# Will this change to a Trainium2 kernel pass its check?

The kernel runs 3 model parts in a row (dcn, ernie, nllbd) on the 8 cores of one Trainium2 chip. It is written with Tile and Bass and kept as a source tree under src/, which a build step joins into one file. The check builds it, runs it in the instruction-level simulator with the race detector on, and compares the outputs with a reference. The source before the change passes.

## The change

~~~diff
--- a/src/ernie/attention.py
+++ b/src/ernie/attention.py
@@ -23,10 +23,13 @@
                 st.mm(ps[:, lo:b1], st.consts.ident[:], mask[:, lo - masked:b1 - masked], False, True)
         softmax.negated_max(st, self.top, ps[:, :keys])
         softmax.exps(st, ps[:, :keys], self.probs[:, :keys], self.sum, self.top)
+        self.done = st.lanes.tau
+    def normalized(self):
+        keys = self.keys
+        self.st.nc.vector.reciprocal(out=self.inv, in_=self.sum)
+        self.st.nc.vector.tensor_scalar(out=self.probs[:, :keys], in0=self.probs[:, :keys], scalar1=self.inv, scalar2=None, op0=ALU.mult)
     def turned(self, tp, pt):
         st, nc, keys, rows = self.st, self.st.nc, self.keys, slice(self.rt * P, (self.rt + 1) * P)
-        nc.vector.reciprocal(out=self.inv, in_=self.sum)
-        nc.vector.tensor_scalar(out=self.probs[:, :keys], in0=self.probs[:, :keys], scalar1=self.inv, scalar2=None, op0=ALU.mult)
         for k in range(-(-keys // P)):
             w = min(P, keys - k * P)
             st.turn(tp[:w, k, :], self.probs[:, k * P:k * P + w])
@@ -43,17 +46,20 @@
             tile = Tile(st, ph, j, rt, count)
             tile.scores(score_tile(count))
             count += 1
-            yield None
             if before:
+                yield max(0, before.done - st.lanes.t)
                 pt = yield from finish(st, ph, before, pt, banks)
             before = tile
-    yield None
+    yield max(0, before.done - st.lanes.t)
     yield from finish(st, ph, before, pt, banks)
 def finish(st, ph, tile, pt, banks):
     nc, kvall, j = st.nc, st.t["ernie.kvall"], tile.j
     if tile.rt == 0:
         pt = st.arena.sb(f"ernie.pt{j % 2}")
     key_tiles = -(-tile.keys // P)
+    st.lanes.tau = tile.done
+    tile.normalized()
+    yield None
     tile.turned(banks.take([P, key_tiles, P], BF, "pt"), pt)
     yield 0
     if tile.rt == TILES - 1:
--- a/src/ernie/mlp.py
+++ b/src/ernie/mlp.py
@@ -2,7 +2,6 @@
 from src.common.config import ACT, ALU, BLOCK, CORES, F32, HT, P, PAIRS, QUARTER, tile_cols
 from src.ernie.config import HID, PHASES
 from src.ernie.enter import inverse_rms
-from src.ernie.oproj import send_h
 FT = 2 * HT
 def gate_up(st, j, banks, rows_banks):
     nc, sb = st.nc, st.arena.sb
@@ -12,8 +11,6 @@
     yield "w:ernie_w_up"
     yield f"hall{j}"
     rows = None
-    if 0 < j < PHASES["b"][-1]:
-        send_h(st, j + 1)
     for n in range(HID):
         ps = banks.take([P, 2, QUARTER], F32, "mlp")
         for k in range(FT):
--- a/src/ernie/oproj.py
+++ b/src/ernie/oproj.py
@@ -44,8 +44,8 @@
     by_quarter = lambda x: x.rearrange("p n (j i) -> p n j i", i=BLOCK)
     nc.vector.tensor_tensor(out=h[:].rearrange("p j n i -> p n j i"), in0=by_quarter(xm[:]), op=ALU.mult,
                             in1=ps[:].rearrange("p (j i) -> p j i", i=BLOCK).unsqueeze(1).to_broadcast([P, HT, t // BLOCK, BLOCK]))
-    send_h(st, 1)
-def send_h(st, j):
-    h = st.t["ernie.hb"][:, j - 1, :, :]
-    st.lanes.later(1500, lambda: st.ex.to_all(st.t[f"ernie.hall{j}"][:], h, f"hall{j}", repeat="R p n f -> S p R n f"))
+    yield None
+    for i, j in enumerate(PHASES["b"]):
+        st.ex.to_all(st.t[f"ernie.hall{j}"][:], h[:, i, :, :], f"hall{j}", repeat="R p n f -> S p R n f")
+        yield 2000
 
--- a/src/schedule.py
+++ b/src/schedule.py
@@ -29,7 +29,8 @@
     st.pair, st.side = st.pid // 2, st.pid % 2
     st.lanes = Lanes()
     st.nc = nc = Timed(nc, st.lanes)
-    st.lanes.patience = dict.fromkeys(("xgbp", "stbp", "kvb", "mixb0", "mixb1", "mixb2", "msbp", "hall1", "hall2", "hall3", "parts1", "parts2", "parts3"), 8000)
+    st.lanes.patience = dict.fromkeys(("xgbp", "stbp", "kvb", "mixb0", "mixb1", "mixb2", "msbp"), 8000)
+    st.lanes.patience |= dict.fromkeys(("hall1", "hall2", "hall3", "parts1", "parts2", "parts3"), 3000)
     y0 = nc.dram_tensor("y0_staged", [1024, D], BF)[:, :]
     y1 = nc.dram_tensor("y1_staged", [768, D], BF)[:, :]
     with tc.sbuf_pool(name="arena", bufs=1) as sbuf, tc.psum_pool(name="banks", bufs=1) as psum, tc.manual_schedule():
@@ -102,7 +103,7 @@
     yield from enter.enter(st, side, "b")
     yield from qkv.qkv(st, "b", ((2, 288), (3, 0), (0, 0), (1, 0), (2, 0)), [range(0, 3), range(3, 6), range(6, 8)], side)
     st.lanes.signal("qkv")
-    yield "handed"
+    yield "y.3"
     yield from qkv.keys(st, "b", side)
     yield from attention.attention(st, "b", lambda i: st.arena.ps(i % 2 * 2, [128, 1024], qkv.F32, "s"), side)
     st.lanes.signal("attended")
@@ -113,7 +114,7 @@
     st.stream.add("qkv", nllbd.LOADS)
     memory.start(st)
     st.stream.run()
-    yield "attended"
+    yield "mem"
     st.stream.add("end", nllbd.LOADS)
     st.stream.run()
 def stores(st, y0):
~~~

## Review

The diff changes the yields "handed" to "y.3" and "attended" to "mem" in src/schedule.py and the patience table. What do the generators around those yields wait on, and which signals bear the names "handed", "y.3", "mem" and "attended"?

~~~text
$ cat -n src/schedule.py | sed -n '20,99p'
20	from src.nllbd.config import VECTORS as NLLBD_VECTORS
21	ORDER = ["first", "start", dcn.STAGE, "qkv", "attn", "end", "last"]
22	LOADS = [*dcn.LOADS, *ernie.LOADS, *nllbd.LOADS]
23	SHARED = [*dcn.SHARED, *ernie.SHARED, *nllbd.SHARED]
24	BUFFERS = [*consts.BUFFERS, *rsqrt.BUFFERS, *dcn.BUFFERS, *ernie.BUFFERS, *nllbd.BUFFERS, *SHARED, *(load.buffer for load in LOADS)]
25	SLOTS = dcn.SLOTS + ernie.SLOTS + nllbd.SLOTS
26	def run(st):
27	    tc, nc = st.tc, st.nc
28	    st.pid = nc.partition_id()
29	    st.pair, st.side = st.pid // 2, st.pid % 2
30	    st.lanes = Lanes()
31	    st.nc = nc = Timed(nc, st.lanes)
32	    st.lanes.patience = dict.fromkeys(("xgbp", "stbp", "kvb", "mixb0", "mixb1", "mixb2", "msbp", "hall1", "hall2", "hall3", "parts1", "parts2", "parts3"), 8000)
33	    y0 = nc.dram_tensor("y0_staged", [1024, D], BF)[:, :]
34	    y1 = nc.dram_tensor("y1_staged", [768, D], BF)[:, :]
35	    with tc.sbuf_pool(name="arena", bufs=1) as sbuf, tc.psum_pool(name="banks", bufs=1) as psum, tc.manual_schedule():
36	        st.arena = Arena(tc, sbuf, psum, BUFFERS, ORDER)
37	        st.stream = Stream(st)
38	        st.consts = Consts(st)
39	        load.start(st)
40	        loads(st)
41	        shared = []
42	        for name, *_ in SHARED:
43	            st.t[name] = st.arena.sb(name)
44	            shared.append(st.t[name])
45	        nllbd.reuse(st)
46	        with exchange.open_exchange(tc, [*shared, y0, y1], SLOTS, st.lanes) as ex:
47	            st.ex = ex
48	            first(st)
49	            lanes(st, y0, y1)
50	            st.lanes.run()
51	            print("LANES", int(st.lanes.t), sorted((int(v), k) for k, v in st.lanes.events.items()))
52	def loads(st):
53	    DCN_VECTORS.load(st, st.nc.scalar)
54	    tables.start(st)
55	    ERNIE_VECTORS.load(st, st.nc.scalar)
56	    NLLBD_VECTORS.load(st, st.nc.scalar)
57	    st.stream.add("start", dcn.LOADS)
58	    st.stream.run()
59	    st.stream.add("start", ernie.LOADS)
60	    st.stream.run()
61	    ffn.start(st)
62	def first(st):
63	    warm_up(st, 7, 36)
64	    rsqrt.constants(st)
65	    nllbd_attention.start(st)
66	    load.turn(st, Banks(st.arena, (0, 1)))
67	    st.lanes.t = st.lanes.tau = 12000
68	def lanes(st, y0, y1):
69	    bank = lambda *b: Banks(st.arena, b)
70	    st.lanes.add(1, cross.lane(st, bank(0, 1), bank(6, 7)))
71	    st.lanes.add(2, deep.lane(st, bank(2, 3, 4, 5)))
72	    st.lanes.add(3, tables.lane(st, bank(6, 7)))
73	    st.lanes.add(2, dcn_out.lane(st, bank(4), y0))
74	    st.lanes.add(1, urgent(st, bank(5, 6, 7), y1))
75	    st.lanes.add(3, steady(st, bank(0, 1, 2, 3), bank(4), y1))
76	    st.lanes.add(0, later_loads(st))
77	    st.lanes.add(4, memory.lane(st, bank(4)))
78	    st.lanes.add(2, fold.lane(st, bank(4)))
79	    st.lanes.add(6, stores(st, y0))
80	    for ph, js in PHASES.items():
81	        for j in js:
82	            st.lanes.add(5, ernie_out.lane(st, ph, j, bank(4), y1, st.outs[1]))
83	def urgent(st, banks, y1):
84	    yield "y"
85	    yield from enter.enter(st, banks, "a")
86	    yield from qkv.qkv(st, "a", ((6, 0), (6, 64), (5, 0)), [range(8)], Banks(st.arena, (7,)))
87	    yield from qkv.keys(st, "a", banks)
88	    yield from attention.attention(st, "a", lambda i: banks.take([128, 512], qkv.F32, "s"), banks)
89	    yield from oproj.oproj(st, "a", banks, banks)
90	    yield from mlp.mlp(st, "a", banks, Banks(st.arena, (4,)))
91	    st.lanes.signal("handed")
92	    small, wide = Banks(st.arena, (5,)), Banks(st.arena, (6, 7))
93	    yield from nllbd_attention.self_attention(st, small, wide)
94	    yield from ffn.project(st, wide, small, 1, "o", lambda: [st.t["nllbd.mix1"][:]], "mix1")
95	    yield from nllbd_attention.cross_attention(st, small, wide, 6)
96	    yield from ffn.project(st, wide, small, 2, "co", lambda: [st.t["nllbd.mix2"][:]], "mix2")
97	    yield from ffn.up(st, small, wide)
98	    yield from ffn.project(st, wide, small, 3, "down", lambda: [st.t["nllbd.hid"][:, k, :] for k in range(4)], "hid")
99	    yield from ffn.store(st, wide, st.outs[2])
~~~

Lines 83 to 91 show "handed" signalled by urgent after mlp "a", which runs with urgent's banks 5, 6 and 7 and with Banks (4,) for its rows; its later stages use banks 5, 6 and 7. The "y.3", "mem" and "attended" sides were not shown. What stands after the changed yields of steady and later_loads?

~~~text
$ cat -n src/schedule.py | sed -n '98,150p'
98	    yield from ffn.project(st, wide, small, 3, "down", lambda: [st.t["nllbd.hid"][:, k, :] for k in range(4)], "hid")
99	    yield from ffn.store(st, wide, st.outs[2])
100	def steady(st, main, side, y1):
101	    yield "shared"
102	    yield from enter.enter(st, side, "b")
103	    yield from qkv.qkv(st, "b", ((2, 288), (3, 0), (0, 0), (1, 0), (2, 0)), [range(0, 3), range(3, 6), range(6, 8)], side)
104	    st.lanes.signal("qkv")
105	    yield "handed"
106	    yield from qkv.keys(st, "b", side)
107	    yield from attention.attention(st, "b", lambda i: st.arena.ps(i % 2 * 2, [128, 1024], qkv.F32, "s"), side)
108	    st.lanes.signal("attended")
109	    yield from oproj.oproj(st, "b", main, side)
110	    yield from mlp.mlp(st, "b", main, side)
111	def later_loads(st):
112	    yield "y"
113	    st.stream.add("qkv", nllbd.LOADS)
114	    memory.start(st)
115	    st.stream.run()
116	    yield "attended"
117	    st.stream.add("end", nllbd.LOADS)
118	    st.stream.run()
119	def stores(st, y0):
120	    yield "y0"
121	    by_engine = lambda x: x.rearrange("(e r) d -> e (r d)", e=8)
122	    st.nc.sync.dma_start(out=by_engine(st.outs[0][:, :]), in_=by_engine(y0), cond=st.pid == 0)
~~~

The waits in the first part of src/schedule.py are names yielded by lanes. Following from the diff hunk, where across src/ are the events "y.3", "mem", "attended" and "handed" signalled?

~~~text
$ grep -rnE 'signal\(|"y\.|yield f?"|"mem"|"attended"' src
src/ernie/tables.py:35:    yield "x3"
src/ernie/mlp.py:12:    yield "w:ernie_w_up"
src/ernie/mlp.py:13:    yield f"hall{j}"
src/ernie/mlp.py:28:    yield "msall"
src/ernie/mlp.py:48:    yield "w:ernie_w_down"
src/ernie/mlp.py:69:    yield f"parts{j}"
src/ernie/mlp.py:78:    st.lanes.signal(f"y{ph}{j}")
src/ernie/qkv.py:23:    yield "w:ernie_w_q"
src/ernie/qkv.py:26:            yield f"xg{ph}p"
src/ernie/qkv.py:42:    yield f"st{ph}p"
src/ernie/qkv.py:62:        st.lanes.signal("shared")
src/ernie/qkv.py:96:    yield f"kv{ph}"
src/ernie/out.py:4:    yield f"y{ph}{j}"
src/ernie/oproj.py:16:    yield "w:ernie_w_o"
src/ernie/oproj.py:39:    yield "msbp"
src/nllbd/fold.py:5:    yield "shared"
src/nllbd/fold.py:13:            yield f"w:nllbd_w_{name}"
src/nllbd/fold.py:28:        st.lanes.signal(f"fold{which}")
src/nllbd/memory.py:16:    yield "shared"
src/nllbd/memory.py:22:        yield f"w:nllbd.memn{m}"
src/nllbd/memory.py:23:        ps = banks.take([P, FT, P], BF, "mem")
src/nllbd/memory.py:28:    yield "w:nllbd_w_cv"
src/nllbd/memory.py:41:    st.lanes.signal("mem")
src/nllbd/attention.py:15:    yield "xin"
src/nllbd/attention.py:20:    yield "folda"
src/nllbd/attention.py:47:    yield "foldc"
src/nllbd/attention.py:59:    yield "mem"
src/nllbd/attention.py:70:    yield f"y.{i}"
src/nllbd/attention.py:102:    st.lanes.signal(event)
src/nllbd/ffn.py:23:    yield f"parts.{i}"
src/nllbd/ffn.py:28:    st.ex.to_all(st.t[f"nllbd.y{i}"], y[:], f"y.{i}", repeat="R p f -> S p R f")
src/nllbd/ffn.py:32:    yield "foldm"
src/nllbd/ffn.py:51:    st.lanes.signal("hid")
src/nllbd/ffn.py:54:    yield "y.3"
src/schedule.py:84:    yield "y"
src/schedule.py:91:    st.lanes.signal("handed")
src/schedule.py:101:    yield "shared"
src/schedule.py:104:    st.lanes.signal("qkv")
src/schedule.py:105:    yield "handed"
src/schedule.py:108:    st.lanes.signal("attended")
(55 lines in all)
~~~

"mem" is signalled at src/nllbd/memory.py:41, "y.3" is an exchange event awaited also at src/nllbd/ffn.py:54, and "attended" is signalled after attention "b" at src/schedule.py:108. Following the "end" loads at src/schedule.py:117, where is "end" placed in the arena and in the load plans?

~~~text
$ grep -rnE '"end"|"attn"|"qkv"|"last"|ORDER|after=' src
src/ernie/plan.py:6:    Load("ernie_w_k", 8, E, "start", "attn"),
src/ernie/plan.py:7:    Load("ernie_w_v", 8, E, "start", "attn"),
src/ernie/plan.py:8:    Load("ernie_w_q", 8, HEADS * E, "start", "attn"),
src/ernie/plan.py:9:    Load("ernie_w_o", K_O, HALF, "start", "attn", tiled=True),
src/ernie/plan.py:10:    Load("ernie_w_gate", 8, HID * P, "start", "end", halves="both"),
src/ernie/plan.py:11:    Load("ernie_w_up", 8, HID * P, "start", "end", halves="both"),
src/ernie/plan.py:12:    Load("ernie_w_down", HID, 2 * HALF, "start", "end", halves=""),
src/ernie/plan.py:19:        (f"ernie.xg{ph}", (P, HT, t), BF, "qkv", "attn"),
src/ernie/plan.py:20:        (f"ernie.st{ph}", (BLOCK, n), F32, "qkv", "attn"),
src/ernie/plan.py:21:        (f"ernie.col{ph}", (BLOCK, 3, 4), F32, "qkv", "end"),
src/ernie/plan.py:22:        (f"ernie.diag{ph}", (BLOCK, 4, BLOCK), F32, "qkv", "end"),
src/ernie/plan.py:23:        (f"ernie.csr{ph}", (P, 4, t), BF, "qkv", "attn"),
src/ernie/plan.py:24:        *((f"ernie.r{ph}{i}", (P, t * 8 if ph == "a" else 432), BF, "qkv", "attn") for i in range(3)),
src/ernie/plan.py:25:        (f"ernie.q{ph}", (P, n, HEADS, BLOCK), BF, "qkv", "attn"),
src/ernie/plan.py:26:        (f"ernie.k{ph}", (P, t), BF, "qkv", "attn"),
src/ernie/plan.py:27:        (f"ernie.kv{ph}", (BLOCK, n, 2 * E), BF, "qkv", "attn"),
src/ernie/plan.py:28:        (f"ernie.mix{ph}", (P, n, HEADS, BLOCK), BF, "attn", "end"),
src/ernie/plan.py:29:        (f"ernie.x2{ph}", (P, HT, t), BF, "attn", "end"),
src/ernie/plan.py:30:        (f"ernie.xm{ph}", (P, HT, t), BF, "attn", "end"),
src/ernie/plan.py:31:        (f"ernie.ms{ph}", (BLOCK, n), F32, "attn", "end"),
src/ernie/plan.py:32:        (f"ernie.h{ph}", (P, n, HT, BLOCK), BF, "attn", "end"),
src/ernie/plan.py:33:        (f"ernie.y{ph}", (P, HT, t), BF, "attn", "end"),
src/ernie/plan.py:38:        (f"ernie.xg{ph}p", (P, HT, t), BF, "start", "end"), (f"ernie.st{ph}p", (BLOCK, n), F32, "start", "end"),
src/ernie/plan.py:39:        (f"ernie.mix{ph}p", (P, n, HEADS, BLOCK), BF, "start", "end"),
src/ernie/plan.py:45:    ("ernie.cs", (P, 4, TOKENS), F32, "start", "attn"),
src/ernie/plan.py:46:    ("ernie.swap", (P, P), BF, "start", "attn"),
src/ernie/plan.py:49:    ("ernie.mask", (P, 3, QUARTERS, BLOCK), BF, "start", "attn"),
src/ernie/plan.py:50:    ("ernie.junk", (BLOCK, BLOCK), F32, "qkv", "end"),
src/ernie/plan.py:51:    *((f"ernie.p{i}", (P, QUARTERS * 192), BF, "qkv", "attn") for i in range(2)),
src/ernie/plan.py:52:    *((f"ernie.pt{i}", (P, 5 + i, HEADS * BLOCK), BF, "qkv", "attn") for i in range(2)),
src/ernie/plan.py:53:    *small_buffers("ernie", 4, 1, "qkv", "attn"),
src/ernie/plan.py:55:    *((f"ernie.hid{i}", (P, HID, QUARTER), BF, "attn", "end") for i in range(2)),
src/ernie/plan.py:56:    *((f"ernie.th{i}", (P, QUARTER), BF, "attn", "end") for i in range(2)),
src/ernie/plan.py:57:    *((f"ernie.g{i}", (P, 2, QUARTER), F32, "attn", "end") for i in range(2)),
src/ernie/plan.py:58:    *((f"ernie.part{i}", wide, BF, "attn", "end") for i in range(2)),
src/ernie/plan.py:59:    *((f"ernie.nat{j}", (BLOCK, HALF), BF, "end" if j else "attn", "end") for j in range(QUARTERS)),
src/ernie/plan.py:60:    ("ernie.ra", (P, QUARTER), F32, "attn", "end"),
src/ernie/plan.py:61:    ("ernie.kt", (P, QUARTERS * QUARTER), BF, "qkv", "attn"),
src/ernie/plan.py:62:    ("ernie.hand", (P, HT, BLOCK // 2), BF, "attn", "end"),
src/ernie/plan.py:63:] + VECTORS.buffers("start", "end")
(89 lines in all)
~~~

src/ernie/plan.py:6-9 lets ernie_w_k, ernie_w_v, ernie_w_q and ernie_w_o live from "start" to "attn"; the nllbd entries were cut off. Hazards so far: "end" loads over tiles still in use after "mem", exchange order after the send_h removal, attention scratch and PSUM banks across the new yield, and engine order from the "y.3" wait. Which nllbd loads and buffers start at "end"?

~~~text
$ grep -rnE '"end"|"attn"|"last"|Load\(|def reuse|"start"' src/nllbd
src/nllbd/plan.py:6:    *(Load(f"nllbd_w_{w}", FT, P, "qkv", "end", halves="both") for w in ("q", "k", "v", "ck", "cv")),
src/nllbd/plan.py:7:    Load("nllbd_w_o", 1, WIDTH, "qkv", "end", halves=""),
src/nllbd/plan.py:8:    Load("nllbd_w_cq", FT, P, "qkv", "end", halves="both"),
src/nllbd/plan.py:9:    Load("nllbd_w_co", 1, WIDTH, "qkv", "end", halves=""),
src/nllbd/plan.py:10:    Load("nllbd_w_up", FT, UP * P, "end", "end", halves="both"),
src/nllbd/plan.py:11:    Load("nllbd_w_down", UP, WIDTH, "end", "end", halves=""),
src/nllbd/plan.py:14:ALL = ("attn", "end")
src/nllbd/plan.py:16:    *((f"nllbd.memn{i}", (P, WIDTH), BF, "qkv", "end") for i in range(2)),
src/nllbd/plan.py:17:    ("nllbd.memt", (P, FT, MEM), BF, "qkv", "end"),
src/nllbd/plan.py:18:    ("nllbd.ck", (P, 2, MEM), BF, "start", "end"),
src/nllbd/plan.py:20:    ("nllbd.mask", (T, 2, T), BF, "start", "end"),
src/nllbd/plan.py:29:    ("nllbd.k", (P, 2, T), BF, "start", "end"),
src/nllbd/plan.py:36:    *((f"nllbd.part{i}", (P, CORES, T), BF, "end" if i == 3 else "attn", "end") for i in (1, 2, 3)),
src/nllbd/plan.py:37:    ("nllbd.hidr", (P, UP, T), F32, "end", "end"),
src/nllbd/plan.py:38:    ("nllbd.hid", (P, UP, T), BF, "end", "end"),
src/nllbd/plan.py:39:    ("nllbd.brow", (P, len(ROWS)), BF, "start", "end"),
src/nllbd/plan.py:40:    ("nllbd.bown", (P, len(ROWS)), F32, "start", "end"),
src/nllbd/plan.py:41:    ("nllbd.bf", (P, VECTORS.n_cols), BF, "start", "end"),
src/nllbd/plan.py:43:    ("nllbd.nat", (T, WIDTH), BF, "end", "end"),
src/nllbd/plan.py:44:] + VECTORS.buffers("start", "end")
src/nllbd/plan.py:45:SHARED = [("nllbd.xin", (P, CORES, HT, BLOCK // 2), BF, "start", "end")]
src/nllbd/plan.py:49:def reuse(st):
~~~

The stage names of ORDER at src/schedule.py:21 go to Arena at src/schedule.py:36. How does src/common/arena.py turn them into offsets, and is anything but program order made to keep two tenants of the same bytes apart?

~~~text
$ cat -n src/common/arena.py | sed -n '1,80p'
1	import math
2	from concourse import mybir
3	BANKS, BANK_BYTES = 8, 2048
4	SBUF_BYTES = 212_480
5	ALIGN = 64
6	def size_of(shape, dtype):
7	    return -(-math.prod(shape[1:]) * mybir.dt.size(dtype) // ALIGN) * ALIGN
8	def pack(buffers, order):
9	    at = {stage: i for i, stage in enumerate(order)}
10	    spans = [(at[first], at[last], size_of(shape, dtype), name) for name, shape, dtype, first, last in buffers]
11	    placed, offsets = [], {}
12	    for a, b, size, name in sorted(spans, key=lambda s: (s[0] - s[1], -s[2])):
13	        place = 0
14	        for lo, hi in sorted((o, o + n) for x, y, n, o in placed if not (y < a or b < x)):
15	            if place + size <= lo:
16	                break
17	            place = max(place, hi)
18	        placed.append((a, b, size, place))
19	        offsets[name] = place
20	        assert place + size <= SBUF_BYTES, f"SBUF plan: {name} ends at {place + size}"
21	    return offsets
22	class Arena:
23	    def __init__(self, tc, sbuf, psum, buffers, order):
24	        self.tc, self.sbuf, self.psum = tc, sbuf, psum
25	        self.offsets = pack(buffers, order)
26	        self.shapes = {b[0]: (b[1], b[2]) for b in buffers}
27	        self.count = 0
28	    def sb(self, name):
29	        shape, dtype = self.shapes[name]
30	        tag = name.replace(".", "_")
31	        return self.sbuf.tile(list(shape), dtype, name=tag, tag=tag, offset=self.offsets[name])
32	    def ps(self, bank, shape, dtype, name="ps"):
33	        assert math.prod(shape[1:]) * mybir.dt.size(dtype) <= (BANKS - bank) * BANK_BYTES
34	        self.count += 1
35	        tag = f"{name}_{self.count}"
36	        return self.psum.tile(list(shape), dtype, name=tag, tag=tag, offset=bank * BANK_BYTES)
37	class Banks:
38	    def __init__(self, arena, banks):
39	        self.arena, self.banks, self.at = arena, list(banks), 0
40	    def take(self, shape, dtype, name="acc"):
41	        bank = self.banks[self.at % len(self.banks)]
42	        self.at += 1
43	        return self.arena.ps(bank, shape, dtype, name)
~~~

src/common/arena.py:8-21 packs by stage interval, so an "end" tenant may share bytes with anything ending at "attn"; src/nllbd/plan.py:10-11 and 37-38 give nllbd_w_up, nllbd_w_down, nllbd.hidr and nllbd.hid that interval. Following st.stream from src/schedule.py:117, where are Stream and Lanes defined, and where are the loads issued and released?

~~~text
$ grep -rnE 'class |def |arena\.sb|release|\.cuts|patience' src/common
src/common/config.py:15:def tile_cols(n, m, base=0):
src/common/arena.py:6:def size_of(shape, dtype):
src/common/arena.py:8:def pack(buffers, order):
src/common/arena.py:22:class Arena:
src/common/arena.py:23:    def __init__(self, tc, sbuf, psum, buffers, order):
src/common/arena.py:28:    def sb(self, name):
src/common/arena.py:32:    def ps(self, bank, shape, dtype, name="ps"):
src/common/arena.py:37:class Banks:
src/common/arena.py:38:    def __init__(self, arena, banks):
src/common/arena.py:40:    def take(self, shape, dtype, name="acc"):
src/common/colnorm.py:2:def square_sums(st, banks, out, x, scale, junk):
src/common/colnorm.py:9:def rows(st, ps, cols, work):
src/common/stream.py:10:class Load:
src/common/stream.py:19:    def buffer(self):
src/common/stream.py:21:    def dmas(self, st, tile, slices):
src/common/stream.py:38:class Stream:
src/common/stream.py:39:    def __init__(self, st):
src/common/stream.py:42:    def add(self, stage, loads, slices=SPARING):
src/common/stream.py:45:                tile = self.st.t[load.name] = self.st.arena.sb(load.name)
src/common/stream.py:47:    def take(self, name, tile, dmas):
src/common/stream.py:55:    def run(self, window=RING):
src/common/lanes.py:6:class Lanes:
src/common/lanes.py:7:    def __init__(self):
src/common/lanes.py:11:        self.patience = {}
src/common/lanes.py:12:    def add(self, priority, lane):
src/common/lanes.py:15:    def matmul(self, columns, passes=1):
src/common/lanes.py:18:    def work(self, engine, elements):
src/common/lanes.py:23:    def signal(self, event):
src/common/lanes.py:25:    def sent(self, event):
src/common/lanes.py:26:        self.events[event] = self.tau + ARRIVE + self.patience.get(event, 0)
src/common/lanes.py:27:    def later(self, wait, trace):
src/common/lanes.py:28:        def lane():
src/common/lanes.py:33:    def run(self):
src/common/routes.py:4:class Route:
src/common/routes.py:5:    def __init__(self, arm, phys):
src/common/routes.py:10:def to_partner(arm):
src/common/routes.py:12:def to_rank(arm, rank):
src/common/routes.py:15:def rank_of(arm):
src/common/routes.py:17:def pair_arms(tc):
src/common/routes.py:19:def rank_arms(tc):
(85 lines in all)
~~~

src/common/stream.py:42-45 allocates a load's arena tile within add, so the time of the "mem" yield sets the allocation order; releases were not among those lines. From that hit: what do add, take and run do with the new tile, and does a stream call wait for the earlier tenant?

~~~text
$ cat -n src/common/stream.py | sed -n '1,75p'
1	from dataclasses import dataclass
2	from concourse import bass, mybir
3	from src.common.config import BF, P
4	BYTES_PER_NS = 220.0
5	BEGIN = 4000.0
6	RING = 6
7	ALL, SPARING = (slice(0, P),), (slice(0, 108), slice(108, P))
8	DMA_INC = 16
9	@dataclass(frozen=True)
10	class Load:
11	    name: str
12	    k_tiles: int
13	    cols: int
14	    first: str
15	    last: str
16	    halves: str = "own"
17	    tiled: bool = False
18	    @property
19	    def buffer(self):
20	        return (self.name, (P, self.k_tiles, self.cols), BF, self.first, self.last)
21	    def dmas(self, st, tile, slices):
22	        src, out = st.ins[self.name], []
23	        n_half = 2 if self.halves else 1
24	        kt = self.k_tiles // n_half
25	        for h in range(n_half):
26	            rows = src[h * kt * P:(h + 1) * kt * P, :]
27	            if self.halves == "own":
28	                c = st.side if h == 0 else 1 - st.side
29	                rows = src[bass.ds(c * (kt * P), kt * P), :]
30	            to = tile[:, h * kt:(h + 1) * kt, :]
31	            if self.tiled:
32	                rows = rows.rearrange("(k p) c -> p k c", p=P)
33	                out += [(to[s, k, :], rows[s, k, :]) for k in range(kt) for s in slices]
34	            else:
35	                rows = rows.rearrange("(p k) c -> p k c", p=P)
36	                out += [(to[s, :, :], rows[s, :, :]) for s in slices]
37	        return out
38	class Stream:
39	    def __init__(self, st):
40	        self.st, self.t, self.waiting = st, BEGIN, []
41	        self.ring = [st.tc.alloc_semaphore(f"stream{i}") for i in range(RING)]
42	    def add(self, stage, loads, slices=SPARING):
43	        for load in loads:
44	            if load.first == stage:
45	                tile = self.st.t[load.name] = self.st.arena.sb(load.name)
46	                self.take(load.name, tile, load.dmas(self.st, tile, slices))
47	    def take(self, name, tile, dmas):
48	        self.waiting.append((tile, dmas))
49	        for dst, _ in dmas:
50	            n = mybir.dt.size(dst.dtype)
51	            for d in dst.shape:
52	                n *= d
53	            self.t = max(self.t, self.st.lanes.t) + n / BYTES_PER_NS
54	        self.st.lanes.events[f"w:{name}"] = self.t
55	    def run(self, window=RING):
56	        nc, done, i = self.st.nc, {}, 0
57	        with self.st.tc.tile_critical(name="stream", done=done):
58	            for tile, dmas in self.waiting:
59	                reached = {}
60	                for dst, src in dmas:
61	                    sem, turn = self.ring[i % window], i // window
62	                    if turn:
63	                        nc.sync.wait_ge(sem, DMA_INC * turn)
64	                    nc.sync.dma_start(out=dst, in_=src).then_inc(sem, DMA_INC)
65	                    reached[i % window] = DMA_INC * (turn + 1)
66	                    i += 1
67	                for lane, value in reached.items():
68	                    done.setdefault((self.ring[lane], value), []).append(tile)
69	        self.waiting = []
~~~

Stream.add was located at src/common/stream.py:42 and Lanes.run at src/common/lanes.py:33. Following the lane yields of src/schedule.py:105 and 116, in what order does Lanes.run resume a lane on an event, on a number and on None?

~~~text
$ cat -n src/common/lanes.py | sed -n '1,80p'
1	import math
2	PE_GHZ = 1.95
3	ARRIVE = 2700
4	HOP = 100
5	COST = {"dve": (75, 1.04), "act": (190, 0.84)}
6	class Lanes:
7	    def __init__(self):
8	        self.t, self.events, self.lanes, self.count = 0.0, {}, [], 0
9	        self.clock = {"dve": 0.0, "act": 0.0}
10	        self.tau = 0.0
11	        self.patience = {}
12	    def add(self, priority, lane):
13	        self.count += 1
14	        self.lanes.append([priority, self.count, lane, 0.0, 0.0])
15	    def matmul(self, columns, passes=1):
16	        self.t += passes * max(columns / PE_GHZ + 2.5, 27)
17	        self.tau = max(self.tau, self.t + HOP)
18	    def work(self, engine, elements):
19	        fixed, each = COST[engine]
20	        start = max(self.clock[engine], self.tau)
21	        self.clock[engine] = start + fixed + each * elements
22	        self.tau = self.clock[engine] + HOP
23	    def signal(self, event):
24	        self.events[event] = self.tau
25	    def sent(self, event):
26	        self.events[event] = self.tau + ARRIVE + self.patience.get(event, 0)
27	    def later(self, wait, trace):
28	        def lane():
29	            yield wait
30	            trace()
31	        self.add(0, lane())
32	        self.lanes[-1][3] = self.lanes[-1][4] = self.tau
33	    def run(self):
34	        while self.lanes:
35	            ready = [(self.events.get(w, math.inf) if isinstance(w, str) else w, p, i, lane) for p, i, lane, w, _ in self.lanes]
36	            first = min(r for r, *_ in ready)
37	            assert first < math.inf, [w for *_, w, _ in self.lanes]
38	            self.t = max(self.t, first)
39	            _, _, i, lane = min((r for r in ready if r[0] <= self.t), key=lambda r: r[1:3])
40	            entry = next(e for e in self.lanes if e[1] == i)
41	            self.tau = max(entry[4], self.t)
42	            try:
43	                wait = next(lane)
44	                entry[3] = wait if isinstance(wait, str) else self.tau if wait is None else self.t + wait
45	                entry[4] = self.tau
46	            except StopIteration:
47	                self.lanes.remove(entry)
~~~

src/common/stream.py:42-46 allocates with no check of earlier tenants, and src/common/lanes.py:33-45 resumes lanes by event time and priority, so after the change the "mem" yield decides when the "end" loads are added. Following the intervals of src/ernie/plan.py:6-12, which constants and which entries beginning at "start" or "first" size the bottom of the arena?

~~~text
$ grep -rnE '^(HEADS|HT|FT|E|HALF|K_O|HID|T|UP|WIDTH|MEM|TOKENS|BLOCK|QUARTERS?|P|BLOCK, .*|D|CORES|STAGE|ALL|.*, (HID|HEADS|HALF|K_O|UP|T|E|P|D|QUARTER|TOKENS|WIDTH|HT)\b.*) = |^ .*\(.*"(start|first)", ("|STAGE)|n_cols =|self.n_cols' src
src/ernie/config.py:4:HEADS, E = 8, 128
src/ernie/config.py:6:HID = 3
src/ernie/config.py:7:K_O = 16
src/ernie/mlp.py:6:FT = 2 * HT
src/ernie/plan.py:6:    Load("ernie_w_k", 8, E, "start", "attn"),
src/ernie/plan.py:7:    Load("ernie_w_v", 8, E, "start", "attn"),
src/ernie/plan.py:8:    Load("ernie_w_q", 8, HEADS * E, "start", "attn"),
src/ernie/plan.py:9:    Load("ernie_w_o", K_O, HALF, "start", "attn", tiled=True),
src/ernie/plan.py:10:    Load("ernie_w_gate", 8, HID * P, "start", "end", halves="both"),
src/ernie/plan.py:11:    Load("ernie_w_up", 8, HID * P, "start", "end", halves="both"),
src/ernie/plan.py:12:    Load("ernie_w_down", HID, 2 * HALF, "start", "end", halves=""),
src/ernie/plan.py:38:        (f"ernie.xg{ph}p", (P, HT, t), BF, "start", "end"), (f"ernie.st{ph}p", (BLOCK, n), F32, "start", "end"),
src/ernie/plan.py:39:        (f"ernie.mix{ph}p", (P, n, HEADS, BLOCK), BF, "start", "end"),
src/ernie/plan.py:43:    ("ernie.csn", (2 * BLOCK, 2, 2, 64), BF, "start", "dcn"),
src/ernie/plan.py:44:    ("ernie.csx", (2 * BLOCK, 2, 2, E), BF, "start", "dcn"),
src/ernie/plan.py:45:    ("ernie.cs", (P, 4, TOKENS), F32, "start", "attn"),
src/ernie/plan.py:46:    ("ernie.swap", (P, P), BF, "start", "attn"),
src/ernie/plan.py:47:    ("ernie.thr", (P, 3), F32, "start", "dcn"),
src/ernie/plan.py:48:    ("ernie.key", (P, QUARTERS, BLOCK), F32, "start", "dcn"),
src/ernie/plan.py:49:    ("ernie.mask", (P, 3, QUARTERS, BLOCK), BF, "start", "attn"),
src/ernie/plan.py:65:    ("ernie.kvall", (P, 6, 2 * E), BF, "start", "end"),
src/ernie/plan.py:67:    ("ernie.msall", (BLOCK, CORES), F32, "start", "end"), ("ernie.msbp", (BLOCK, 3), F32, "start", "end"),
src/ernie/plan.py:68:    *((f"ernie.hall{j}", wide, BF, "start", "end") for j in range(QUARTERS)),
src/ernie/plan.py:69:    *((f"ernie.parts{j}", wide, BF, "start", "end") for j in range(QUARTERS)),
src/nllbd/config.py:5:FT = 2 * HT
src/nllbd/config.py:6:UP = 4
src/nllbd/plan.py:14:ALL = ("attn", "end")
src/nllbd/plan.py:18:    ("nllbd.ck", (P, 2, MEM), BF, "start", "end"),
src/nllbd/plan.py:20:    ("nllbd.mask", (T, 2, T), BF, "start", "end"),
src/nllbd/plan.py:29:    ("nllbd.k", (P, 2, T), BF, "start", "end"),
src/nllbd/plan.py:39:    ("nllbd.brow", (P, len(ROWS)), BF, "start", "end"),
src/nllbd/plan.py:40:    ("nllbd.bown", (P, len(ROWS)), F32, "start", "end"),
src/nllbd/plan.py:41:    ("nllbd.bf", (P, VECTORS.n_cols), BF, "start", "end"),
src/nllbd/attention.py:6:HEADS = [slice(0, E), slice(E, 2 * E)]
src/dcn/plan.py:4:STAGE = "dcn"
src/dcn/plan.py:6:    Load("dcn_w_c0", 8, HALF, "start", STAGE),
src/dcn/plan.py:7:    Load("dcn_w_d1", 8, 2 * HALF, "start", STAGE),
src/dcn/plan.py:8:    Load("dcn_w_c1", 8, HALF, "start", STAGE),
src/dcn/plan.py:9:    Load("dcn_w_c2", 8, HALF, "start", STAGE),
src/dcn/plan.py:10:    Load("dcn_w_d2", 16, HALF, "start", STAGE),
(64 lines in all)
~~~

src/ernie/config.py:4-7 and src/ernie/plan.py:8-9 give equal sizes of 8*8*128*2 = 16384 bytes for ernie_w_q and 16*HALF*2 for ernie_w_o, both from "start" to "attn"; HALF was not printed. Hazard: hidr and hid could take ernie_w_o before oproj "b". When a tile is placed over a live tile at a given offset, what does Tile do?

~~~text
$ grep -rnE '[Oo]verlap.*(tile|slot|release|offset|wait)|manual_schedule|released? .*(tile|slot|overlap)|(deadlock|cycle).*(tile|release|slot|wait)|used after|after .*release' docs
(library or docs, not printed)
~~~

docs/trainium-docs/programming-models/02-tile.md:48 says hand-placed tiles may overlap, and that the first write of a new tile waits for tiles written earlier there; the rest was cut off. Which uses does that wait cover, and what follows in that page if the older tile, such as ernie_w_o under nllbd.hidr, is read in lines traced later?

~~~text
$ cat -n docs/trainium-docs/programming-models/02-tile.md | sed -n '44,68p'
(library or docs, not printed)
~~~

Line 48 of 02-tile.md says that a tile placed by offset gets its first write only after the last use of every tile that was written on its bytes before; that line does not limit those uses to ones traced earlier. HALF, the persistent base and ffn.up were not read, so the overlap with ernie_w_o is likely, not proven. Does the changed kernel fail by such a cycle?

## Verdict

1. src/schedule.py:105 now waits for "y.3", so attention "b" and oproj "b" are traced after the "y.3" exchange. Line 116 now waits for "mem", so the "end" loads come before them.
2. Before, "attended" (line 108) held those loads back until attention "b" was traced.
3. src/common/arena.py:12-19 packs by stage. ernie_w_q and ernie_w_o end at "attn" (src/ernie/plan.py:8-9); nllbd_w_up, nllbd_w_down, nllbd.hidr and nllbd.hid exist at "end" alone (src/nllbd/plan.py:10-11, 37-38), so sharing is allowed. With span 3 the former sit low; the two loads likely fill ernie_w_q, and hidr and hid likely reach ernie_w_o. HALF and the base were not read.
4. For a tile placed by offset, Tile holds back the first write until the last use of the older tiles on its bytes. oproj "b" likely reads ernie_w_o, after "y.3" in engine order; hidr's write precedes the "y.3" exchange (src/schedule.py:97-98). The write waits for oproj, and oproj stands on the manually ordered tensor engine behind the projection that needs hid. This is a cycle, and it weighs most.
5. Tiles of "qkv" to "attn" that attention "b" likely reads, such as ernie.qb (src/ernie/plan.py:25), may carry a similar risk under the "end" loads.
6. Still open: the order of the hall exchanges once send_h is gone, and the softmax scratch kept across the new yield. Neither was read to the end, and both weigh less.

Forecast: deadlock.

## The check

~~~text
tile_stack_dcn_ernie_nllbd.py: 38 modules, 1676 lines
E   concourse.bass_interp.DeadlockException: Deadlock detected!
E   Tile nllbd_hidr_7092 (needed by I-7094, InstTensorTensor from src/common/timed.py:11) is waiting for a slot of tag 'nllbd_hidr' (without tag= or offset=, a tile's tag is its name) of pool 'arena' (bufs=1); live tiles on the bytes of that tag's free slots: ernie_w_o_252.
E   If tiles on the same bytes must be live at the same time, give one of them other bytes, for example with offset= or a larger ring window.
Core 0 deadlocked waiting for tile slot nllbd_hidr_7092 (space=SB, bytes=196608, tag=Some("nllbd_hidr_arena_102")) in I-7094
(cores stuck: [0]; every core's waits and its program are in check.log)
1 failed
~~~

## Finding the cause

The message names nllbd_hidr waiting on ernie_w_o_252, so the overlap with ernie_w_o is real. Keeping ernie_w_o to "end" would keep hidr off its bytes, and likely put hidr on another tile that ends at "attn". Following keys at src/schedule.py:106, now traced after "y.3", which start-to-attn tiles does qkv read before the wait?

~~~text
$ cat -n src/ernie/qkv.py | sed -n '12,91p'
12	        self.q = [part(place, P, len(heads), t) for place, heads in zip(places[2:], groups)]
13	        self.fresh = set(banks)
14	        self.bank_of = [bank for bank, _ in places]
15	    def first(self, i):
16	        bank = self.bank_of[i]
17	        new = bank in self.fresh
18	        self.fresh.discard(bank)
19	        return new
20	def project(st, ph, sums, groups):
21	    own, other = st.t[f"ernie.xg{ph}"], st.t[f"ernie.xg{ph}p"]
22	    wq, wk, wv = (st.t[f"ernie_w_{n}"] for n in "qkv")
23	    yield "w:ernie_w_q"
24	    for k in range(2 * HT):
25	        if k == HT:
26	            yield f"xg{ph}p"
27	        x = own[:, k, :] if k < HT else other[:, k - HT, :]
28	        last = k == 2 * HT - 1
29	        st.mm(sums.k[:, 0, :], wk[:, k, :], x, sums.first(0), last)
30	        for i in range(sums.v.shape[1]):
31	            st.mm(sums.v[:, i, :], x[:, i * BLOCK:(i + 1) * BLOCK], wv[:, k, :], sums.first(1), last)
32	        for g, (ps, heads) in enumerate(zip(sums.q, groups)):
33	            for i, h in enumerate(heads):
34	                st.mm(ps[:, i, :], wq[:, k, h * E:(h + 1) * E], x, sums.first(2 + g), last)
35	        yield 0
36	def qkv(st, ph, places, groups, side):
37	    nc, sb = st.nc, st.arena.sb
38	    t, js = tokens(ph), PHASES[ph]
39	    t0 = js[0] * BLOCK
40	    sums = Sums(st, ph, places, groups)
41	    yield from project(st, ph, sums, groups)
42	    yield f"st{ph}p"
43	    rcol = inverse_rms(st, ph, st.t[f"ernie.st{ph}"][:], st.t[f"ernie.st{ph}p"][:])
44	    kv = sb(f"ernie.kv{ph}")
45	    for i in range(len(js)):
46	        nc.scalar.activation(out=kv[:, i, E:], in_=sums.v[:, i, :], func=ACT.Copy, scale=rcol[:, i:i + 1])
47	    yield None
48	    rows = side.take([P, t], F32, "rows")
49	    colnorm.rows(st, rows, rcol, sb(f"ernie.diag{ph}"))
50	    csr = sb(f"ernie.csr{ph}")
51	    nc.vector.tensor_tensor(out=csr[:], in0=st.t["ernie.cs"][:, :, t0:t0 + t], in1=rows[:].unsqueeze(1).to_broadcast([P, 4, t]), op=ALU.mult)
52	    k_own, q = sb(f"ernie.k{ph}"), sb(f"ernie.q{ph}")
53	    yield None
54	    yield from rotated(st, ph, k_own[:].unsqueeze(1), sums.k, side, csr[:, 0:2, :])
55	    yield None
56	    ps = side.take([BLOCK, len(js), E], BF, "kt")
57	    for i in range(len(js)):
58	        st.turn(ps[:, i, :], k_own[:, i * BLOCK:(i + 1) * BLOCK])
59	    nc.scalar.copy(out=kv[:, :, :E], in_=ps[:])
60	    share(st, ph, kv)
61	    if ph == "a":
62	        st.lanes.signal("shared")
63	    for ps, heads in zip(sums.q, groups):
64	        out = q[:, :, heads[0]:heads[-1] + 1, :].rearrange("p j h i -> p h j i")
65	        yield from rotated(st, ph, out, ps, side, csr[:, 2:4, :])
66	    st.t[f"ernie.q{ph}"] = q
67	def rotated(st, ph, out, ps, side, table):
68	    nc, n, t = st.nc, ps.shape[1], ps.shape[2]
69	    qb, t1, t2 = (st.arena.sb(f"ernie.r{ph}{i}")[:, :n * t].rearrange("p (h t) -> p h t", h=n) for i in range(3))
70	    nc.scalar.copy(out=qb, in_=ps)
71	    yield None
72	    turned = side.take([P, n, t], F32, "turn")
73	    st.mm(turned[:], st.t["ernie.swap"][:], qb, True, True)
74	    of = lambda i: table[:, i:i + 1, :].to_broadcast([P, n, t])
75	    nc.vector.tensor_tensor(out=t1, in0=qb, in1=of(0), op=ALU.mult)
76	    nc.vector.tensor_tensor(out=t2, in0=turned[:], in1=of(1), op=ALU.mult)
77	    j = dict(j=t // BLOCK)
78	    sum_of = (t1, t2) if len(out.shape) == 3 else (t1.rearrange("p h (j i) -> p h j i", **j), t2.rearrange("p h (j i) -> p h j i", **j))
79	    nc.vector.tensor_tensor(out=out, in0=sum_of[0], in1=sum_of[1], op=ALU.add)
80	    yield 0
81	def share(st, ph, kv):
82	    kvall, js = st.t["ernie.kvall"], PHASES[ph]
83	    split = QUARTER - P
84	    arrive = [kvall[:, 0, :], kvall[:split, 1, :]] if ph == "a" else [kvall[split:, 1, :], kvall[:, 2:, :]]
85	    def pieces(rank):
86	        g, out = rank // 2, []
87	        for n_j, j in enumerate(js):
88	            i, tok = 0, QUARTER * j + BLOCK * g
89	            while i < BLOCK:
90	                n = min(BLOCK - i, (tok // P + 1) * P - tok)
91	                out.append((kv[i:i + n, n_j, :], kvall[tok % P:tok % P + n, tok // P, :]))
~~~

The start-to-attn entries at src/ernie/plan.py:6-9, 45, 46 and 49 were printed; the values of t, n and wide, which size other entries, were not. Which buffers of the ernie plan stay live through "attn", and what sizes decide the neighbour of ernie_w_o?

~~~text
$ cat -n src/ernie/plan.py | sed -n '1,72p'
1	from src.common.config import BF, BLOCK, CORES, F32, HALF, HT, P, QUARTER, QUARTERS, TOKENS
2	from src.common.softmax import small_buffers
3	from src.common.stream import Load
4	from src.ernie.config import E, HEADS, HID, K_O, PHASES, VECTORS
5	LOADS = [
6	    Load("ernie_w_k", 8, E, "start", "attn"),
7	    Load("ernie_w_v", 8, E, "start", "attn"),
8	    Load("ernie_w_q", 8, HEADS * E, "start", "attn"),
9	    Load("ernie_w_o", K_O, HALF, "start", "attn", tiled=True),
10	    Load("ernie_w_gate", 8, HID * P, "start", "end", halves="both"),
11	    Load("ernie_w_up", 8, HID * P, "start", "end", halves="both"),
12	    Load("ernie_w_down", HID, 2 * HALF, "start", "end", halves=""),
13	]
14	def tokens(ph):
15	    return BLOCK * len(PHASES[ph])
16	def per_phase(ph):
17	    n, t = len(PHASES[ph]), tokens(ph)
18	    return [
19	        (f"ernie.xg{ph}", (P, HT, t), BF, "qkv", "attn"),
20	        (f"ernie.st{ph}", (BLOCK, n), F32, "qkv", "attn"),
21	        (f"ernie.col{ph}", (BLOCK, 3, 4), F32, "qkv", "end"),
22	        (f"ernie.diag{ph}", (BLOCK, 4, BLOCK), F32, "qkv", "end"),
23	        (f"ernie.csr{ph}", (P, 4, t), BF, "qkv", "attn"),
24	        *((f"ernie.r{ph}{i}", (P, t * 8 if ph == "a" else 432), BF, "qkv", "attn") for i in range(3)),
25	        (f"ernie.q{ph}", (P, n, HEADS, BLOCK), BF, "qkv", "attn"),
26	        (f"ernie.k{ph}", (P, t), BF, "qkv", "attn"),
27	        (f"ernie.kv{ph}", (BLOCK, n, 2 * E), BF, "qkv", "attn"),
28	        (f"ernie.mix{ph}", (P, n, HEADS, BLOCK), BF, "attn", "end"),
29	        (f"ernie.x2{ph}", (P, HT, t), BF, "attn", "end"),
30	        (f"ernie.xm{ph}", (P, HT, t), BF, "attn", "end"),
31	        (f"ernie.ms{ph}", (BLOCK, n), F32, "attn", "end"),
32	        (f"ernie.h{ph}", (P, n, HT, BLOCK), BF, "attn", "end"),
33	        (f"ernie.y{ph}", (P, HT, t), BF, "attn", "end"),
34	    ]
35	def shared_of(ph):
36	    n, t = len(PHASES[ph]), tokens(ph)
37	    return [
38	        (f"ernie.xg{ph}p", (P, HT, t), BF, "start", "end"), (f"ernie.st{ph}p", (BLOCK, n), F32, "start", "end"),
39	        (f"ernie.mix{ph}p", (P, n, HEADS, BLOCK), BF, "start", "end"),
40	    ]
41	wide = (P, CORES, HT, BLOCK)
42	BUFFERS = [
43	    ("ernie.csn", (2 * BLOCK, 2, 2, 64), BF, "start", "dcn"),
44	    ("ernie.csx", (2 * BLOCK, 2, 2, E), BF, "start", "dcn"),
45	    ("ernie.cs", (P, 4, TOKENS), F32, "start", "attn"),
46	    ("ernie.swap", (P, P), BF, "start", "attn"),
47	    ("ernie.thr", (P, 3), F32, "start", "dcn"),
48	    ("ernie.key", (P, QUARTERS, BLOCK), F32, "start", "dcn"),
49	    ("ernie.mask", (P, 3, QUARTERS, BLOCK), BF, "start", "attn"),
50	    ("ernie.junk", (BLOCK, BLOCK), F32, "qkv", "end"),
51	    *((f"ernie.p{i}", (P, QUARTERS * 192), BF, "qkv", "attn") for i in range(2)),
52	    *((f"ernie.pt{i}", (P, 5 + i, HEADS * BLOCK), BF, "qkv", "attn") for i in range(2)),
53	    *small_buffers("ernie", 4, 1, "qkv", "attn"),
54	    *per_phase("a"), *per_phase("b"),
55	    *((f"ernie.hid{i}", (P, HID, QUARTER), BF, "attn", "end") for i in range(2)),
56	    *((f"ernie.th{i}", (P, QUARTER), BF, "attn", "end") for i in range(2)),
57	    *((f"ernie.g{i}", (P, 2, QUARTER), F32, "attn", "end") for i in range(2)),
58	    *((f"ernie.part{i}", wide, BF, "attn", "end") for i in range(2)),
59	    *((f"ernie.nat{j}", (BLOCK, HALF), BF, "end" if j else "attn", "end") for j in range(QUARTERS)),
60	    ("ernie.ra", (P, QUARTER), F32, "attn", "end"),
61	    ("ernie.kt", (P, QUARTERS * QUARTER), BF, "qkv", "attn"),
62	    ("ernie.hand", (P, HT, BLOCK // 2), BF, "attn", "end"),
63	] + VECTORS.buffers("start", "end")
64	SHARED = [
65	    ("ernie.kvall", (P, 6, 2 * E), BF, "start", "end"),
66	    *shared_of("a"), *shared_of("b"),
67	    ("ernie.msall", (BLOCK, CORES), F32, "start", "end"), ("ernie.msbp", (BLOCK, 3), F32, "start", "end"),
68	    *((f"ernie.hall{j}", wide, BF, "start", "end") for j in range(QUARTERS)),
69	    *((f"ernie.parts{j}", wide, BF, "start", "end") for j in range(QUARTERS)),
70	]
71	SLOTS = 2 * (4 + 2 + 4 + 2 + 8 + 4)
~~~

The message places nllbd_hidr on the bytes of ernie_w_o, and src/nllbd/plan.py:36-43 lists further buffers that begin at "end". What are the shapes and intervals of all buffers of this plan, so that the tenants of the bytes of ernie_w_o can be sized?

~~~text
$ cat -n src/nllbd/plan.py | sed -n '1,60p'
1	from src.common.config import BF, BLOCK, CORES, F32, HT, P
2	from src.common.config import D as WIDTH
3	from src.common.stream import Load
4	from src.nllbd.config import COLUMNS, FT, MEM, ROWS, T, UP, VECTORS
5	LOADS = [
6	    *(Load(f"nllbd_w_{w}", FT, P, "qkv", "end", halves="both") for w in ("q", "k", "v", "ck", "cv")),
7	    Load("nllbd_w_o", 1, WIDTH, "qkv", "end", halves=""),
8	    Load("nllbd_w_cq", FT, P, "qkv", "end", halves="both"),
9	    Load("nllbd_w_co", 1, WIDTH, "qkv", "end", halves=""),
10	    Load("nllbd_w_up", FT, UP * P, "end", "end", halves="both"),
11	    Load("nllbd_w_down", UP, WIDTH, "end", "end", halves=""),
12	]
13	full = (P, FT, T)
14	ALL = ("attn", "end")
15	BUFFERS = [
16	    *((f"nllbd.memn{i}", (P, WIDTH), BF, "qkv", "end") for i in range(2)),
17	    ("nllbd.memt", (P, FT, MEM), BF, "qkv", "end"),
18	    ("nllbd.ck", (P, 2, MEM), BF, "start", "end"),
19	    ("nllbd.cv", (P, MEM // P, P), BF, *ALL),
20	    ("nllbd.mask", (T, 2, T), BF, "start", "end"),
21	    *((f"nllbd.x{i}", full, BF, *ALL) for i in range(2)),
22	    ("nllbd.xc", full, BF, *ALL),
23	    ("nllbd.junk", (T, T), F32, *ALL),
24	    ("nllbd.col", (T, 4), F32, *ALL),
25	    ("nllbd.diag", (T, 1, T), F32, *ALL),
26	    ("nllbd.rows", (P, T), F32, *ALL),
27	    ("nllbd.qk", (P, 2, T), F32, *ALL),
28	    ("nllbd.q", (P, T), BF, *ALL),
29	    ("nllbd.k", (P, 2, T), BF, "start", "end"),
30	    ("nllbd.v", (T, P), BF, *ALL),
31	    ("nllbd.sm", (T, 6), F32, *ALL),
32	    ("nllbd.p", (T, 2, MEM), BF, *ALL),
33	    ("nllbd.pt", (P, MEM // P, 2, T), BF, *ALL),
34	    *((f"nllbd.mix{i}", (P, T), BF, *ALL) for i in (1, 2)),
35	    *((f"nllbd.y{i}.own", (P, T), BF, *ALL) for i in (1, 2, 3)),
36	    *((f"nllbd.part{i}", (P, CORES, T), BF, "end" if i == 3 else "attn", "end") for i in (1, 2, 3)),
37	    ("nllbd.hidr", (P, UP, T), F32, "end", "end"),
38	    ("nllbd.hid", (P, UP, T), BF, "end", "end"),
39	    ("nllbd.brow", (P, len(ROWS)), BF, "start", "end"),
40	    ("nllbd.bown", (P, len(ROWS)), F32, "start", "end"),
41	    ("nllbd.bf", (P, VECTORS.n_cols), BF, "start", "end"),
42	    *((f"nllbd.fold_{w}", (P, UP if w == "up" else 1), F32, *ALL) for w in COLUMNS),
43	    ("nllbd.nat", (T, WIDTH), BF, "end", "end"),
44	] + VECTORS.buffers("start", "end")
45	SHARED = [("nllbd.xin", (P, CORES, HT, BLOCK // 2), BF, "start", "end")]
46	REUSED = {"nllbd.parts1": ("dcn.h1p", 0), "nllbd.y1": ("dcn.h1p", 1), "nllbd.parts2": ("dcn.x1p", 0), "nllbd.y2": ("dcn.x2p", 0),
47	          "nllbd.parts3": ("dcn.h1p", 0), "nllbd.y3": ("dcn.h2p", 0)}
48	SLOTS = 2 * 7
49	def reuse(st):
50	    n = CORES * T
51	    for name, (old, at) in REUSED.items():
52	        flat = st.t[old][:].rearrange("p n t -> p (n t)")
53	        st.t[name] = flat[:, at * n:(at + 1) * n].rearrange("p (r t) -> p r t", r=CORES)
~~~

The plan lines sized the neighbours: hidr, printed as 196608 bytes, is 1536 per partition, so T is 96; among the other tiles that begin at "end", hid has 768, nllbd.part3 1536 and nllbd.nat likely 2048. src/ernie/qkv.py:51 reads ernie.cs and line 34 reads ernie_w_q before "y.3". Does keeping ernie_w_o to "end" move the small tiles onto ernie.cs and clear the cycle?

The message has nllbd_hidr wait for the bytes of ernie_w_o_252, still live. src/ernie/plan.py:9 lets ernie_w_o end at "attn" and src/nllbd/plan.py:37 lets nllbd.hidr begin at "end", so pack in src/common/arena.py gives both the same bytes. The changed yield "y.3" in steady moves attention "b" and oproj "b", which waits for w:ernie_w_o, behind the "y.3" exchange. The urgent lane needs hidr and hid for project 3, which sends "y.3". The first write of hidr must await the last use of ernie_w_o, which now stands behind that projection in the manual engine order. The interval of ernie_w_o no longer describes its life; the patch extends it to "end", so that it overlaps the stage of those tiles. The diff line that likely set this off is yield "handed" becoming yield "y.3".

~~~diff
--- a/src/ernie/plan.py
+++ b/src/ernie/plan.py
@@ -6,7 +6,7 @@
     Load("ernie_w_k", 8, E, "start", "attn"),
     Load("ernie_w_v", 8, E, "start", "attn"),
     Load("ernie_w_q", 8, HEADS * E, "start", "attn"),
-    Load("ernie_w_o", K_O, HALF, "start", "attn", tiled=True),
+    Load("ernie_w_o", K_O, HALF, "start", "end", tiled=True),
     Load("ernie_w_gate", 8, HID * P, "start", "end", halves="both"),
     Load("ernie_w_up", 8, HID * P, "start", "end", halves="both"),
     Load("ernie_w_down", HID, 2 * HALF, "start", "end", halves=""),
~~~

The build likely accepts the plan, with nllbd.hidr on bytes of ernie_w_k and ernie_w_v, last read in qkv "b" before "y.3". The kernel likely passes; the chief risk is that pack meets its SBUF limit, or another tile that ends at "attn".

~~~text
tile_stack_dcn_ernie_nllbd.py: 38 modules, 1676 lines
Relative error of output 0 in the simulator: 4.344e-03
Relative error of output 1 in the simulator: 5.609e-03
Relative error of output 2 in the simulator: 7.102e-03
1 passed
~~~

## Why

The build stopped with a deadlock of tile slots: nllbd_hidr waited for bytes on which ernie_w_o was live. In src/ernie/plan.py ernie_w_o ended at "attn" and in src/nllbd/plan.py nllbd.hidr began at "end", so pack in src/common/arena.py could let them share bytes. The change put oproj "b", which yields "w:ernie_w_o", behind "y.3"; urgent reaches that exchange through the "down" projection of nllbd.hid, so each side waited for the other. Extending ernie_w_o to "end", with the rest of the change kept, passed. That bears out the shared bytes; no run isolates the "y.3" yield from the other hunks. In these runs the kernel deadlocked when nllbd.hidr lay on bytes of ernie_w_o while a use of ernie_w_o stood behind work needing nllbd.hid, and passed when the plan kept their bytes apart.

Read before the verdict: src/schedule.py:20-99, src/schedule.py:98-150, src/common/arena.py:1-80, src/common/stream.py:1-75, src/common/lanes.py:1-80, docs/trainium-docs/programming-models/02-tile.md:44-68.
